# Will this change to a Trainium2 kernel pass its check?

The kernel runs 3 model parts in a row (bertl, mixerl, mpt1b) on the 8 cores of one Trainium2 chip. It is written with Tile and Bass and kept as a source tree under src/, which a build step joins into one file. The check builds it, runs it in the instruction-level simulator with the race detector on, and compares the outputs with a reference. The source before the change passes.

## The change

~~~diff
--- a/src/bertl/attention.py
+++ b/src/bertl/attention.py
@@ -58,12 +58,15 @@
         transpose_mix(k, self.mix, mixT, 1, 3)
         self.own = arena.sb("mixA", [P, CORES, PAIRS, RUN], BF16)
         releases = [mixerl_tokens.receive_channels(k), *ffn.receive(k)]
-        k.exchange.all_to_all((self.own, self.own[:]), (mixT, mixT[:]), "R p k S c -> S p R k c", releases)
+        k.exchange.opened.wait(k.nc.gpsimd)
+        self.arrival = k.exchange.all_to_all((self.own, self.own[:]), (mixT, mixT[:]), "R p k S c -> S p R k c", releases)
     def spread(self):
         nc, arena = self.k.nc, self.k.arena
         kept, rest = arena.sb("mixK", [P, KT, KEPT], BF16), arena.sb("mixR", [P, KT, REST], BF16)
         at = self.own[:].rearrange("p (b g) k c -> p b (g k) c", b=2)
+        self.arrival.wait(nc.vector, nc.scalar)
         nc.vector.tensor_copy(out=kept[:, :, :RUN], in_=at[:, 0])
         nc.vector.tensor_copy(out=kept[:, :, RUN:], in_=at[:, 1, :, : KEPT - RUN])
-        return kept, rest, nc.scalar.copy(out=rest[:], in_=at[:, 1, :, KEPT - RUN :])
+        nc.scalar.copy(out=rest[:], in_=at[:, 1, :, KEPT - RUN :])
+        return kept, rest
 
--- a/src/bertl/layer.py
+++ b/src/bertl/layer.py
@@ -4,23 +4,28 @@
 from src.bertl.ffn import Ffn
 from src.bertl.out import rows
 from src.common.arena import Banks
-def start(k, tables):
+from src.mixerl import tokens as mixerl_tokens
+from src.mpt1b import norm as mpt1b_norm
+def start(k):
     attention = Attention(k)
     attention.transposes()
     k.consts.make_columns(Banks(k.arena, [0, 1]))
     k.consts.scale_columns("bq", PAIRS, SCALE)
     attention.projections()
+    mpt1b_norm.prepare(k)
+    mixerl_tokens.prepare(k)
     attention.run()
-    k.stream.add_late()
+    k.stream.hold()
     parts = proj.begin(k)
-    k.warm.run(12, 0)
+    k.rows.spread(Banks(k.arena, (0, 1, 2, 3)))
+    k.warm.run(4, 0)
     hT, rest = proj.run(k, attention, parts)
     ffn = Ffn(k)
     ffn.share("kept", hT)
     ffn.up("kept", 0)
     ffn.share("rest", rest.to_features())
-    tables()
     ffn.up("kept", 1)
+    k.stream.issue(2)
     ffn.take_down()
     ffn.down_other("kept")
     total = ffn.down_own("kept", (0, 1))
--- a/src/bertl/out.py
+++ b/src/bertl/out.py
@@ -13,7 +13,7 @@
     halves = [slice(h * CHUNK, (h + 1) * CHUNK) for h in range(2)]
     stats.normalize(y[:count, halves[0]], total.half(0))
     stats.normalize_act(y[:count, halves[1]], total.half(1))
-    gain, bias = k.consts.rows["gm0"], k.consts.rows["bm0"]
+    gain, bias = k.rows["gm0"], k.rows["bm0"]
     for cols in halves:
         gain_bias_rows(k, y[:count, cols], y[:count, cols], gain[:count, cols], bias[:count, cols])
     return y, RowsOut(k, f"y0_{name}", count, D, k.outs[0], pieces)
--- a/src/bertl/plan.py
+++ b/src/bertl/plan.py
@@ -3,7 +3,7 @@
 from src.common.dims import D, KT
 from src.common.loads import deep_chunks, interleaved, wide_chunks
 from src.common.tokens import BLOCK, KEPT, REST
-SETS = (("kept", KEPT, "b.out"), ("rest", REST, "b.rest"))
+SETS = (("kept", KEPT, "b.down"), ("rest", REST, "b.rest"))
 BUFS = [
     *(Buf(f"xs{t}", D * 2, "b.load", "b.load") for t in range(TT)),
     Buf("xT", KT * BLOCK * 2, "b.load", "b.attn"),
@@ -25,10 +25,10 @@
     *(Buf(f"hid_{n}{i}", UNIT_TILES * t * 2, "b.proj", last) for n, t, last in SETS for i in range(2)),
     *(Buf(f"back_{n}", KT * t * 2, "b.proj", last) for n, t, last in SETS),
     *(Buf(f"{f}_{n}", KT * t * 2, "b.down", last) for n, t, last in SETS for f in ("forth", "zT")),
-    *(Buf(n, D * 2, "b.up", "b.rest") for n in ("gm0", "bm0")),
-    Buf("gb_rows", 4 * D * 2, "b.up", "b.up"),
+    *(Buf(n, D * 2, "b.proj", "m.up") for n in ("gm0", "bm0")),
+    Buf("packed_rows", 4 * D * 2, "b.load", "b.proj"),
     Buf("y_kept", D * 2, "b.out", "m.up"),
-    Buf("y_rest", D * 2, "b.rest", "m.up"),
+    Buf("y_rest", D * 2, "m.join", "m.up"),
 ]
 def loads(k):
     ins = k.ins
--- a/src/bertl/proj.py
+++ b/src/bertl/proj.py
@@ -3,7 +3,7 @@
 from src.common.loads import ROWS
 from src.common.norm import RowStats
 from src.common.tokens import KEPT, REST
-from src.common.transpose import gain_bias_features, to_features
+from src.common.transpose import to_features
 HALVES = [slice(h * CHUNK, (h + 1) * CHUNK) for h in range(2)]
 class Part:
     def __init__(self, k, name, banks, places):
@@ -14,7 +14,7 @@
     def begin(self):
         k, rows, x = self.k, self.rows, self.k.take(f"x_{self.name}")
         for ps, cols in zip(self.ps, HALVES):
-            k.nc.tensor.matmul(ps[:rows], lhsT=k.consts.ones[0:1, :rows], rhs=k.consts.rows["bo"][0:1, cols], start=True, stop=False)
+            k.nc.tensor.matmul(ps[:rows], lhsT=k.consts.ones[0:1, :rows], rhs=k.consts.singles["bo"][0:1, cols], start=True, stop=False)
             k.nc.tensor.matmul(ps[:rows], lhsT=k.consts.ident[:rows, :rows], rhs=x[:rows, cols], start=False, stop=False)
     def project(self, mix, w):
         for ps, cols in zip(self.ps, HALVES):
@@ -38,8 +38,7 @@
 def run(k, attention, parts):
     w = [k.stream.take("wo0.0"), k.stream.take("wo0.1")]
     kept, rest = parts
-    mix_kept, mix_rest, copied = attention.spread()
-    k.stream.resume(copied)
+    mix_kept, mix_rest = attention.spread()
     kept.project(mix_kept, w)
     kept.normalize()
     rest.project(mix_rest, w)
--- /dev/null
+++ b/src/common/arrival.py
@@ -0,0 +1,7 @@
+class Arrival:
+    def __init__(self, sem, count, tile):
+        self.sem, self.count, self.tile = sem, count, tile
+    def wait(self, *engines):
+        for engine in engines:
+            engine.wait_ge(self.sem, engine.to_reg(self.count), synchronizes=[engine.lower_ap(self.tile[:])])
+
--- a/src/common/consts.py
+++ b/src/common/consts.py
@@ -18,7 +18,7 @@
 )
 class Consts:
     def __init__(self, k):
-        self.k, self.where, self.tables, self.rows = k, {}, [], {}
+        self.k, self.where, self.tables, self.singles = k, {}, [], {}
         nc, arena = k.nc, k.arena
         self.ident = arena.sb("ident", [P, P], BF16)
         masks.make_identity(nc, self.ident[:])
@@ -58,19 +58,8 @@
     def column(self, name, k=0):
         t, at = self.where[name]
         return self.tables[t][:, at + k : at + k + 1]
-    def load_row(self, name, source, partitions=P):
-        n = self.k.ins[source].shape[0]
-        tile = self.k.arena.sb(name, [partitions, n], BF16)
-        view = self.k.ins[source][:].unsqueeze(0).broadcast_to([partitions, n])
-        load(self.k, self.k.tc.alloc_semaphore(f"row_{name}"), tile, [(tile[:], view)])
-        self.rows[name] = tile
-    def load_spread_rows(self, names):
-        self.packed = self.k.arena.sb("gb_rows", [1, len(names), 1024], BF16)
-        pieces = [(self.packed[:, i, :], self.k.ins[source][:].unsqueeze(0)) for i, (_, source) in enumerate(names)]
-        load(self.k, self.k.tc.alloc_semaphore("gb_rows"), self.packed, pieces)
-        self.spread = [name for name, _ in names]
-    def spread_rows(self):
-        for i, name in enumerate(self.spread):
-            self.rows[name] = self.k.arena.sb(name, [P, 1024], BF16)
-            self.k.nc.gpsimd.partition_broadcast(self.rows[name][:], self.packed[:, i, :])
+    def load_single(self, name, source):
+        tile = self.k.arena.sb(name, [1, self.k.ins[source].shape[0]], BF16)
+        load(self.k, self.k.tc.alloc_semaphore(f"row_{name}"), tile, [(tile[:], self.k.ins[source][:].unsqueeze(0))])
+        self.singles[name] = tile
 
--- a/src/common/exchange.py
+++ b/src/common/exchange.py
@@ -1,4 +1,5 @@
-from src.common.dims import CORES
+from src.common.arrival import Arrival
+from src.common.dims import BF16, CORES, P
 ARRIVALS = 2 * CORES
 class Exchange:
     def __init__(self, k):
@@ -8,13 +9,18 @@
         arrived = tc.alloc_semaphore(f"arrived{self.count}", fresh=True)
         sent = tc.alloc_semaphore(f"sent{self.count}", fresh=True)
         self.count += 1
-        done = {(arrived, ARRIVALS): [out[0]], (sent, pool.remote_dma_broadcast_local_sem_inc): [src[0], *releases]}
-        with tc.tile_critical(done=done):
+        with tc.tile_critical(done={(sent, pool.remote_dma_broadcast_local_sem_inc): [src[0], out[0], *releases]}):
             if releases:
                 pool.clobber_nop([pool.lower_ap(t[:]) for t in releases])
             pool.remote_dma_broadcast_einops(out[1], src[1], remote_sem=arrived, local_sem=sent, **word)
+        return Arrival(arrived, ARRIVALS, out[0])
+    def open(self):
+        arena = self.k.arena
+        out, src = (arena.sb("opening", [P, CORES, 2], BF16, part=i * CORES * 4) for i in range(2))
+        self.k.nc.gpsimd.memset(src[:], 0.0)
+        self.opened = self.all_to_all((out, out[:]), (src, src[:]), "R p S c -> S p R c")
     def all_to_all(self, out, src, pattern, releases=()):
-        self._broadcast(out, src, releases, rearrange=pattern)
+        return self._broadcast(out, src, releases, rearrange=pattern)
     def all_gather(self, out, src, pattern, releases=()):
-        self._broadcast(out, src, releases, repeat=pattern)
+        return self._broadcast(out, src, releases, repeat=pattern)
 
--- a/src/common/mlp.py
+++ b/src/common/mlp.py
@@ -25,8 +25,10 @@
         self.hid = [k.arena.sb(f"hid_{name}{i}", [P, units, self.tokens], BF16) for i in range(2)]
         self.back = k.arena.sb(f"back_{name}", [P, TILES, self.tokens], BF16)
     def swap(self):
-        self.k.pair.swap(self.other, self.hT, [self.back])
+        self.arrival = self.k.pair.swap(self.other, self.hT, [self.back])
     def up(self, which, chunks, bias, banks):
+        if which:
+            self.arrival.wait(self.k.nc.tensor)
         up(self.k, chunks, (self.hT, self.other)[which], self.hid[which], bias, banks)
     def down_other(self, chunks, banks):
         k = self.k
@@ -37,7 +39,7 @@
             else:
                 k.nc.vector.tensor_copy(out=part[:, m, :], in_=ps)
         down(k, chunks, self.hid[1], banks, copy)
-        k.pair.swap(self.back, part)
+        self.arrival = k.pair.swap(self.back, part)
     def down_own(self, chunks, banks, bias, sum_banks, residual=None):
         k = self.k
         out = k.arena.sb(f"zT_{self.name}", [P, TILES, self.tokens], BF16)
@@ -55,6 +57,7 @@
             total.add(out, m)
         return total
     def add_back(self, total):
+        self.arrival.wait(self.k.nc.tensor)
         for m in range(TILES):
             total.add(self.back, m, last=m % (TILES // 2) == TILES // 2 - 1)
 
--- a/src/common/pair.py
+++ b/src/common/pair.py
@@ -1,3 +1,4 @@
+from src.common.arrival import Arrival
 from src.common.cores import ARMS, rank_of, route
 ENGINES = 16
 class Pair:
@@ -8,10 +9,11 @@
         arrived = tc.alloc_semaphore(f"pair_arrived{self.count}", fresh=True)
         sent = tc.alloc_semaphore(f"pair_sent{self.count}", fresh=True)
         self.count += 1
-        with tc.tile_critical(done={(arrived, ENGINES): [out], (sent, ENGINES): [src, *releases]}):
+        with tc.tile_critical(done={(sent, ENGINES): [src, out, *releases]}):
             if releases:
                 pool.clobber_nop([pool.lower_ap(t[:]) for t in releases])
             for arm in pool.switch_core_id(n=ARMS):
                 pid, routing_id, mask = route(arm, rank_of(arm) ^ 1, ENGINES)
                 pool.remote_dma(out[:], src[:], arrived, sent, pid, routing_id, mask)
+        return Arrival(arrived, ENGINES, out)
 
--- a/src/common/root.py
+++ b/src/common/root.py
@@ -1,4 +1,5 @@
 from concourse import mybir
+from src.common.arrival import Arrival
 from src.common.cores import ARMS, rank_of, route
 from src.common.dims import CORES
 ENGINES = 8
@@ -17,8 +18,7 @@
         sync = self.k.nc.sync
         for arm in self.k.tc.SwitchCoreId([mybir.EngineType.SP], n=ARMS):
             if rank_of(arm) == 0:
-                whole = [sync.lower_ap(self.buffer[:])]
-                sync.wait_ge(self.arrived, sync.to_reg(CORES * ENGINES), synchronizes=whole)
+                Arrival(self.arrived, CORES * ENGINES, self.buffer).wait(sync)
                 for out, source in stores:
                     sync.dma_start(out=out, in_=source)
 
--- /dev/null
+++ b/src/common/rows.py
@@ -0,0 +1,24 @@
+from src.common.dims import BF16, CHUNK, F32, P
+from src.common.stream import load
+class Rows:
+    def __init__(self, k, sources):
+        self.k, self.sources, self.tiles = k, sources, {}
+    def load(self):
+        k = self.k
+        self.packed = k.arena.sb("packed_rows", [1, len(self.sources), 1024], BF16)
+        pieces = [(self.packed[:, i, :], k.ins[s][:].unsqueeze(0)) for i, s in enumerate(self.sources.values())]
+        load(k, k.tc.alloc_semaphore("packed_rows"), self.packed, pieces)
+    def spread(self, banks):
+        nc = self.k.nc
+        for i, name in enumerate(self.sources):
+            tile = self.tiles[name] = self.k.arena.sb(name, [P, 1024], BF16)
+            for h in range(2):
+                cols, ps = slice(h * CHUNK, (h + 1) * CHUNK), banks.tile([P, CHUNK], F32, "row")
+                nc.tensor.matmul(ps[:], lhsT=self.k.consts.ones[0:1, :], rhs=self.packed[:, i, cols], start=True, stop=True)
+                if h:
+                    nc.scalar.copy(out=tile[:, cols], in_=ps[:])
+                else:
+                    nc.vector.tensor_copy(out=tile[:, cols], in_=ps[:])
+    def __getitem__(self, name):
+        return self.tiles[name]
+
--- a/src/common/state.py
+++ b/src/common/state.py
@@ -10,6 +10,7 @@
     stream: object = None
     exchange: object = None
     pair: object = None
+    rows: object = None
     pid: object = None
     warm: object = None
     kept: dict = field(default_factory=dict)
--- a/src/common/stream.py
+++ b/src/common/stream.py
@@ -24,7 +24,8 @@
         self.used, self.tiles = deque(), {}
         self.issued = self.taken = 0
         self.held, self.gate = False, None
-    def issue(self, count=99):
+    def issue(self, count=99, after=None):
+        self.gate = after
         while count and self.free_slots and self.issued < len(self.loads):
             one, slot = self.loads[self.issued], self.free_slots.popleft()
             tile = self.k.arena.sb(f"ring{slot}", one.shape, BF16)
@@ -51,7 +52,4 @@
             self.issue()
     def hold(self):
         self.held = True
-    def resume(self, after=None):
-        self.held, self.gate = False, after
-        self.issue()
 
--- a/src/mixerl/channels.py
+++ b/src/mixerl/channels.py
@@ -5,11 +5,12 @@
 from src.common.tokens import KEPT
 from src.common.transpose import to_features
 from src.mixerl.tokens import EPS
-def join(k, y, t_in):
+def join(k, y, arrival):
     nc = k.nc
     x2 = k.arena.sb("x2", [KEPT, D], F32)
     stats = RowStats(k, KEPT, 2)
-    t, bias = t_in[:].rearrange("p r c -> p (r c)"), k.take("btd")
+    arrival.wait(nc.vector)
+    t, bias = arrival.tile[:].rearrange("p r c -> p (r c)"), k.take("btd")
     for half in range(2):
         cols = slice(half * CHUNK, (half + 1) * CHUNK)
         add = nc.vector.scalar_tensor_tensor(out=x2[:, cols], in0=t[:, cols], scalar=bias[:], in1=y[:KEPT, cols], op0=ALU.add, op1=ALU.add)
@@ -27,9 +28,10 @@
     nc = k.nc
     banks = Banks(k.arena, (2, 3, 4, 5, 6, 7))
     w = [k.stream.take(f"cup{u}.{a}") for u in range(2) for a in range(2)]
-    for which in range(2):
-        shared.up(which, w, "cup", banks)
-        fillers[which]()
+    shared.up(0, w, "cup", Banks(k.arena, (2, 3, 4, 5)))
+    fillers[0]()
+    shared.up(1, w, "cup", banks)
+    fillers[1]()
     k.stream.free(4)
     w = [k.stream.take(f"cdown{j}") for j in range(4)]
     shared.down_other(w, banks)
--- a/src/mixerl/layer.py
+++ b/src/mixerl/layer.py
@@ -2,8 +2,8 @@
 from src.common.outputs import RowsOut
 from src.common.tokens import KEPT, KEPT_PIECES
 from src.mixerl import channels, tokens
-def channel_mix(k, y, t_in, after_join, fillers):
-    x2, shared, first = channels.join(k, y, t_in)
+def channel_mix(k, y, arrival, after_join, fillers):
+    x2, shared, first = channels.join(k, y, arrival)
     after_join(first)
     y1, stats = channels.mlp(k, x2, shared, fillers)
     return y1, stats, RowsOut(k, "y1", KEPT, D, k.outs[1], KEPT_PIECES)
--- a/src/mixerl/plan.py
+++ b/src/mixerl/plan.py
@@ -4,10 +4,10 @@
 from src.common.stream import Load
 from src.common.tokens import KEPT, KEPT_PIECES, rows_of_all
 BUFS = [
-    *(Buf(n, D * 2, "b.up", "m.norm") for n in ("gt", "bt")),
-    Buf("btd", 2, "b.up", "m.join"),
-    Buf("wtd", 4 * 768 * 2, "b.up", "b.up"),
-    Buf("wtd_own", 4 * 768 * 2, "b.up", "m.tokens"),
+    *(Buf(n, D * 2, "b.proj", "m.norm") for n in ("gt", "bt")),
+    Buf("btd", 2, "b.load", "m.join"),
+    Buf("wtd", 4 * 768 * 2, "b.load", "b.attn"),
+    Buf("wtd_own", 4 * 768 * 2, "b.load", "m.tokens"),
     Buf("h0", D * 2, "m.norm", "m.tokens"),
     Buf("h0A", D * 2, "b.attn", "m.tokens"),
     Buf("gT", 4 * P * 2, "m.tokens", "m.tokens"),
--- a/src/mixerl/tokens.py
+++ b/src/mixerl/tokens.py
@@ -37,17 +37,19 @@
     stats.add(y[:KEPT])
     stats.finish(EPS)
     h = k.arena.sb("h0", [KEPT, D], BF16)
-    gain, bias = k.consts.rows["gt"], k.consts.rows["bt"]
+    gain, bias = k.rows["gt"], k.rows["bt"]
     for half in range(2):
         cols = slice(half * CHUNK, (half + 1) * CHUNK)
         stats.normalize(h[:, cols], y[:KEPT, cols])
         gain_bias_rows(k, h[:, cols], h[:, cols], gain[:KEPT, cols], bias[:KEPT, cols])
     out, t_in = k.take("h0A"), k.arena.sb("t_in", [KEPT, CORES, P], BF16)
-    k.exchange.all_to_all((out, out[:]), (h, h[:].rearrange("p (s c) -> p s c", s=CORES)), "R p S c -> S p R c", [t_in])
+    src = (h, h[:].rearrange("p (s c) -> p s c", s=CORES))
+    arrival = k.exchange.all_to_all((out, out[:]), src, "R p S c -> S p R c", [t_in])
     k.put(t_in=t_in)
-    return out
-def mix(k, h):
-    nc = k.nc
+    return arrival
+def mix(k, arrival):
+    nc, h = k.nc, arrival.tile
+    arrival.wait(nc.tensor)
     w = k.stream.take("wtu")
     gT = k.arena.sb("gT", [P, HT, P], BF16)
     banks = Banks(k.arena, [2, 3, 4, 5])
@@ -69,6 +71,6 @@
         else:
             nc.vector.tensor_copy(out=t_out[:, :4, :], in_=ps[:])
     t_in = k.take("t_in")
-    k.exchange.all_to_all((t_in, t_in[:]), (t_out, t_out[:]), "R p S c -> S p R c", [mpt1b_norm.receive_tokens(k), receive_other(k)])
-    return t_in
+    releases = [mpt1b_norm.receive_tokens(k), receive_other(k)]
+    return k.exchange.all_to_all((t_in, t_in[:]), (t_out, t_out[:]), "R p S c -> S p R c", releases)
 
--- a/src/mpt1b/layer.py
+++ b/src/mpt1b/layer.py
@@ -3,22 +3,26 @@
 from src.common.root import ToRoot
 from src.mpt1b import mlp, norm
 from src.mpt1b.plan import CHUNKS, TOKENS
+LAG = 2
 def run(k, y1, stats, folded, after_gather):
-    n = norm.gather(k, y1, stats)
-    after_gather(n)
+    arrival = norm.gather(k, y1, stats)
+    k.warm.run(12, 3)
+    after_gather(arrival)
+    arrival.wait(k.nc.tensor)
     banks = Banks(k.arena, (4, 5, 6, 7, 2, 3))
-    hid = mlp.up(k, folded.w, n, banks)
+    hid = mlp.up(k, folded.w, arrival.tile, banks)
     pick = k.take("pick")
     images = [ToRoot(k, f"y2_{c}", k.nc.dram_tensor(f"y2_image{c}", [TOKENS, CHUNK], BF16)) for c in range(CHUNKS)]
     w = [k.stream.take(f"tdown{j}") for j in range(4)]
     waiting = []
     for c in range(CHUNKS):
         waiting.append(mlp.down_chunk(k, c, w, hid, y1, pick, banks))
-        if c:
-            finish_chunk(k, c - 1, waiting[c - 1], images[c - 1])
-    finish_chunk(k, CHUNKS - 1, waiting[-1], images[-1])
-def finish_chunk(k, c, every, image):
-    y2 = mlp.reduce_chunk(k, c, every, c % 2)
+        if c >= LAG:
+            finish_chunk(k, c - LAG, waiting[c - LAG], images[c - LAG])
+    for c in range(CHUNKS - LAG, CHUNKS):
+        finish_chunk(k, c, waiting[c], images[c])
+def finish_chunk(k, c, arrival, image):
+    y2 = mlp.reduce_chunk(k, c, arrival, c % 2)
     image.send(image.buffer[:, :].rearrange("(t p) (s f) -> s p t f", p=P, s=CORES), y2, y2[:])
     image.stores([(k.outs[2][:, c * CHUNK : (c + 1) * CHUNK], image.buffer[:, :])])
 
--- a/src/mpt1b/mlp.py
+++ b/src/mpt1b/mlp.py
@@ -14,7 +14,7 @@
             self.w = [w[a] for a in sorted(w)]
         for t in tiles:
             lo, hi = (self.w[j // ROWS][:, j % ROWS, :] for j in (t, KT + t))
-            scaled = self.k.arena.sb("fold", [P, D], F32, part=t % 2 * 4 * D)
+            scaled = self.k.arena.sb("fold", [P, D], F32)
             nc.vector.tensor_scalar_mul(scaled[:], hi, column("gm", KT + t))
             nc.vector.scalar_tensor_tensor(out=lo, in0=lo, scalar=column("gm", t), in1=scaled[:], op0=ALU.mult, op1=ALU.add)
 def up(k, w, tokens, banks):
@@ -43,9 +43,10 @@
             k.nc.vector.tensor_copy(out=part[:, t, :], in_=ps[:])
     every = k.look("parts")[c]
     slices = part[:].rearrange("p t (s f) -> p t s f", s=CORES)
-    k.exchange.all_to_all((every, every[:]), (part, slices), "R p t S f -> S p R t f")
-    return every
-def reduce_chunk(k, c, every, bank):
+    return k.exchange.all_to_all((every, every[:]), (part, slices), "R p t S f -> S p R t f")
+def reduce_chunk(k, c, arrival, bank):
+    arrival.wait(k.nc.tensor)
+    every = arrival.tile
     ps = k.arena.ps(bank, [P, 2, SLICE], F32, "sum")
     accumulate(k, ps[:], [(k.consts.ident[:], every[:, r]) for r in range(CORES)])
     y2 = k.arena.sb(f"y2_{c}", [P, 2, SLICE], BF16)
--- a/src/mpt1b/norm.py
+++ b/src/mpt1b/norm.py
@@ -35,8 +35,6 @@
     nT = k.arena.sb("n3T", [P, KT, ODDS], BF16)
     nc.vector.tensor_copy(out=nT[:], in_=ps[:, :, 1 : 2 * ODDS : 2])
     every, parts = k.take("n3A"), [k.arena.sb(f"parts{c}", [P, CORES, 2, SLICE], BF16) for c in range(CHUNKS)]
-    k.exchange.all_gather((every, every[:]), (nT, nT[:]), "R p k c -> S p R k c", parts)
     k.put(parts=parts)
-    k.warm.run(14, 3)
-    return every
+    return k.exchange.all_gather((every, every[:]), (nT, nT[:]), "R p k c -> S p R k c", parts)
 
--- a/src/mpt1b/plan.py
+++ b/src/mpt1b/plan.py
@@ -8,12 +8,12 @@
 DOWN_ROWS = 2
 UP_ORDER = (0, 2, 1, 3)
 BUFS = [
-    Buf("pick", TOKENS * 2, "b.up", "t.down"),
-    Buf("pick_wide", TOKENS * 2 * 2, "b.up", "b.up"),
+    Buf("pick", TOKENS * 2, "b.load", "t.down"),
+    Buf("pick_wide", TOKENS * 2 * 2, "b.load", "b.load"),
     Buf("n3", D * 2, "t.norm", "t.norm"),
     Buf("n3T", KT * ODDS * 2, "t.norm", "t.norm"),
     Buf("n3A", KT * TOKENS * 2, "m.tokens", "t.up"),
-    Buf("fold", 2 * D * 4, "m.up", "m.down"),
+    Buf("fold", D * 4, "m.up", "m.down"),
     Buf("thid", KT * TOKENS * 2, "t.up", "t.down"),
     *(Buf(f"part{c}", 2 * CHUNK * 2, "t.down", "t.out") for c in range(CHUNKS)),
     *(Buf(f"parts{c}", 2 * CHUNK * 2, "t.norm", "t.out") for c in range(CHUNKS)),
--- a/src/schedule.py
+++ b/src/schedule.py
@@ -2,12 +2,13 @@
 from src.bertl import load_x
 from src.bertl import plan as bertl_plan
 from src.bertl.out import rows as bertl_rows
-from src.common.arena import Buf, open_arena
+from src.common.arena import Banks, Buf, open_arena
 from src.common.consts import Consts
 from src.common.dims import CHUNK_BYTES
 from src.common.exchange import Exchange
 from src.common.order import ENGINES
 from src.common.pair import Pair
+from src.common.rows import Rows
 from src.common.stages import STAGES
 from src.common.state import Kernel
 from src.common.stream import Stream
@@ -17,15 +18,16 @@
 from src.mixerl import plan as mixerl_plan
 from src.mixerl import tokens as mixerl_tokens
 from src.mpt1b import layer as mpt1b
-from src.mpt1b import norm as mpt1b_norm
 from src.mpt1b.mlp import Folded
 from src.mpt1b import plan as mpt1b_plan
-SLOTS, LATE_SLOTS = 12, 4
+SLOTS, LATE_SLOTS = 14, 4
+LATE_FROM = "b.out"
+ROWS = {"gm0": "bertl_g_m", "bm0": "bertl_b_m", "gt": "mixerl_g_t0", "bt": "mixerl_b_t0"}
 def common_bufs():
     first, last = STAGES[0], STAGES[-1]
     bufs = [Buf(f"ring{i}", CHUNK_BYTES, first, last) for i in range(SLOTS)]
-    bufs += [Buf(f"ring{SLOTS + i}", CHUNK_BYTES, "b.proj", last) for i in range(LATE_SLOTS)]
-    bufs += [Buf("ident", 256, first, last), Buf("ones", 256, first, last), Buf("zeros", 1024, first, last), Buf("col_rows", 512, first, first), Buf("minus_half", 4, first, last)]
+    bufs += [Buf(f"ring{SLOTS + i}", CHUNK_BYTES, LATE_FROM, last) for i in range(LATE_SLOTS)]
+    bufs += [Buf("ident", 256, first, last), Buf("ones", 256, first, last), Buf("zeros", 1024, first, last), Buf("opening", 64, first, last), Buf("col_rows", 512, first, first), Buf("minus_half", 4, first, last)]
     bufs += [Buf("col_table0", 512, first, last), Buf("col_table1", 512, first, last)]
     return bufs
 def run(tc, ins, outs):
@@ -38,45 +40,48 @@
         loads(k)
         layers(k)
 def loads(k):
-    k.consts = Consts(k)
+    k.consts, k.rows = Consts(k), Rows(k, ROWS)
     k.consts.load_columns()
-    k.pid = k.nc.sync.partition_id()
-    load_x.load_block(k, k.pid)
+    k.exchange.open()
+    pid = k.nc.sync.partition_id()
+    load_x.load_block(k, pid)
     k.stream.issue(3)
-    k.consts.load_row("bo", "bertl_b_o", 1)
-    load_x.load_own(k, k.pid)
+    k.consts.load_single("bo", "bertl_b_o")
+    k.rows.load()
+    load_x.load_own(k, pid)
+    k.stream.issue(6)
+    mixerl_tokens.load(k, pid)
     k.stream.issue()
-    k.stream.hold()
-def tables(k):
-    k.consts.load_spread_rows((("gm0", "bertl_g_m"), ("bm0", "bertl_b_m"), ("gt", "mixerl_g_t0"), ("bt", "mixerl_b_t0")))
-    mixerl_tokens.load(k, k.pid)
-    mpt1b_norm.prepare(k)
-    k.consts.spread_rows()
-    mixerl_tokens.prepare(k)
 def layers(k):
-    y, kept_out, ffn = bertl.start(k, lambda: tables(k))
-    k.stream.hold()
-    h = mixerl_tokens.scatter(k, y)
+    y, kept_out, ffn = bertl.start(k)
+    k.stream.add_late()
+    k.stream.issue(3)
+    arrival = mixerl_tokens.scatter(k, y)
     ffn.up("rest", 0)
     ffn.up("rest", 1)
     ffn.ups_done()
     ffn.down_other("rest")
-    t_in = mixerl_tokens.mix(k, h)
-    total = ffn.down_own("rest", (0, 1))
+    arrival = mixerl_tokens.mix(k, arrival)
+    total = ffn.down_own("rest", (6, 7), Banks(k.arena, (2, 3, 4, 5)))
     ffn.add_back("rest", total)
     k.stream.free(4)
-    y_rest, rest_out = bertl_rows(k, "rest", total)
+    arrival.wait(k.nc.gpsimd)
+    kept_out.send(y, y[:KEPT, :])
     def after_join(join):
-        k.stream.resume(join)
-        kept_out.send(y, y[:KEPT, :])
+        k.stream.issue(4, join)
+        y_rest, rest_out = bertl_rows(k, "rest", total)
         rest_out.send(y_rest, y_rest[:REST, :])
         kept_out.store()
         rest_out.store()
+        k.stream.issue(2)
     folded = Folded(k)
     fillers = [lambda: folded.fold(range(4)), lambda: folded.fold(range(4, 8))]
-    y1, stats, y1_out = mixerl.channel_mix(k, y, t_in, after_join, fillers)
-    def after_gather(n):
+    y1, stats, y1_out = mixerl.channel_mix(k, y, arrival, after_join, fillers)
+    def after_gather(arrival):
+        arrival.wait(k.nc.gpsimd)
         y1_out.send(y1, y1[:, :])
+        arrival.wait(k.nc.sync)
+        k.stream.issue()
         y1_out.store()
     mpt1b.run(k, y1, stats, folded, after_gather)
 
~~~

## Review

The diff moves lifetimes such as wtd, pick and gm0 between stage names like b.load and b.proj, and y_rest from b.rest to m.join. Where are the stages set, and at which lines does the code or a plan name them?

~~~text
$ grep -rnE 'STAGES|"b\.rest"|"m\.join"|Buf\(' src
src/mpt1b/plan.py:11:    Buf("pick", TOKENS * 2, "b.up", "t.down"),
src/mpt1b/plan.py:12:    Buf("pick_wide", TOKENS * 2 * 2, "b.up", "b.up"),
src/mpt1b/plan.py:13:    Buf("n3", D * 2, "t.norm", "t.norm"),
src/mpt1b/plan.py:14:    Buf("n3T", KT * ODDS * 2, "t.norm", "t.norm"),
src/mpt1b/plan.py:15:    Buf("n3A", KT * TOKENS * 2, "m.tokens", "t.up"),
src/mpt1b/plan.py:16:    Buf("fold", 2 * D * 4, "m.up", "m.down"),
src/mpt1b/plan.py:17:    Buf("thid", KT * TOKENS * 2, "t.up", "t.down"),
src/mpt1b/plan.py:18:    *(Buf(f"part{c}", 2 * CHUNK * 2, "t.down", "t.out") for c in range(CHUNKS)),
src/mpt1b/plan.py:19:    *(Buf(f"parts{c}", 2 * CHUNK * 2, "t.norm", "t.out") for c in range(CHUNKS)),
src/mpt1b/plan.py:20:    *(Buf(f"y2_{c}", 2 * SLICE * 2, "t.down", "t.out") for c in range(CHUNKS)),
src/bertl/plan.py:6:SETS = (("kept", KEPT, "b.out"), ("rest", REST, "b.rest"))
src/bertl/plan.py:8:    *(Buf(f"xs{t}", D * 2, "b.load", "b.load") for t in range(TT)),
src/bertl/plan.py:9:    Buf("xT", KT * BLOCK * 2, "b.load", "b.attn"),
src/bertl/plan.py:10:    *(Buf(f"{n}{i}", BLOCK * 2, "b.load", "b.attn") for n in ("qe", "qo", "ke", "ko") for i in range(2)),
src/bertl/plan.py:11:    Buf("v", TT * HEADS * HV * 2, "b.load", "b.attn"),
src/bertl/plan.py:12:    *(Buf(f"pt{i}", TT * BLOCK * 2, "b.attn", "b.attn") for i in range(2)),
src/bertl/plan.py:13:    Buf("mix", TT * 256 * 2, "b.qkv", "b.attn"),
src/bertl/plan.py:14:    Buf("mixT", 2 * BLOCK * 2, "b.attn", "b.proj"),
src/bertl/plan.py:15:    Buf("mixA", 2 * BLOCK * 2, "b.load", "b.proj"),
src/bertl/plan.py:16:    Buf("mixK", KT * KEPT * 2, "b.proj", "b.proj"),
src/bertl/plan.py:17:    Buf("mixR", KT * REST * 2, "b.proj", "b.proj"),
src/bertl/plan.py:18:    Buf("x_kept", D * 2, "b.load", "b.proj"),
src/bertl/plan.py:19:    Buf("x_rest", D * 2, "b.load", "b.proj"),
src/bertl/plan.py:20:    Buf("bo", D * 2, "b.load", "b.proj"),
src/bertl/plan.py:21:    Buf("n_kept", D * 2, "b.proj", "b.proj"),
src/bertl/plan.py:22:    Buf("n_rest", D * 2, "b.proj", "b.up"),
src/bertl/plan.py:23:    *(Buf(f"hT_{n}", KT * t * 2, "b.proj", last) for n, t, last in SETS),
src/bertl/plan.py:24:    *(Buf(f"other_{n}", KT * t * 2, "b.attn", last) for n, t, last in SETS),
src/bertl/plan.py:25:    *(Buf(f"hid_{n}{i}", UNIT_TILES * t * 2, "b.proj", last) for n, t, last in SETS for i in range(2)),
src/bertl/plan.py:26:    *(Buf(f"back_{n}", KT * t * 2, "b.proj", last) for n, t, last in SETS),
src/bertl/plan.py:27:    *(Buf(f"{f}_{n}", KT * t * 2, "b.down", last) for n, t, last in SETS for f in ("forth", "zT")),
src/bertl/plan.py:28:    *(Buf(n, D * 2, "b.up", "b.rest") for n in ("gm0", "bm0")),
src/bertl/plan.py:29:    Buf("gb_rows", 4 * D * 2, "b.up", "b.up"),
src/bertl/plan.py:30:    Buf("y_kept", D * 2, "b.out", "m.up"),
src/bertl/plan.py:31:    Buf("y_rest", D * 2, "b.rest", "m.up"),
src/schedule.py:11:from src.common.stages import STAGES
src/schedule.py:25:    first, last = STAGES[0], STAGES[-1]
src/schedule.py:26:    bufs = [Buf(f"ring{i}", CHUNK_BYTES, first, last) for i in range(SLOTS)]
src/schedule.py:27:    bufs += [Buf(f"ring{SLOTS + i}", CHUNK_BYTES, "b.proj", last) for i in range(LATE_SLOTS)]
src/schedule.py:28:    bufs += [Buf("ident", 256, first, last), Buf("ones", 256, first, last), Buf("zeros", 1024, first, last), Buf("col_rows", 512, first, first), Buf("minus_half", 4, first, last)]
(63 lines in all)
~~~

The list showed 63 matches and 40 lines; src/common/stages.py and src/mixerl/plan.py were cut off, so the stage order is unanswered. src/common/arena.py decides placement. How does it place and treat part= and sb names?

~~~text
$ cat -n src/common/arena.py | sed -n '1,80p'
1	from contextlib import contextmanager
2	from dataclasses import dataclass
3	import concourse.bass as bass
4	from src.common.dims import BANK, P
5	ALIGN = 64
6	SBUF_BYTES = 192 * 1024
7	@dataclass(frozen=True)
8	class Buf:
9	    name: str
10	    bytes: int
11	    first: str
12	    last: str
13	def pack(bufs, stages, limit=SBUF_BYTES):
14	    order = {s: i for i, s in enumerate(stages)}
15	    placed, offsets = [], {}
16	    for b in sorted(bufs, key=lambda b: (-(order[b.last] - order[b.first]), -b.bytes)):
17	        lo, hi = order[b.first], order[b.last]
18	        assert lo <= hi, b
19	        size = -(-b.bytes // ALIGN) * ALIGN
20	        taken = sorted((o, o + n) for o, n, f, l in placed if f <= hi and lo <= l)
21	        at = 0
22	        for start, end in taken:
23	            if at + size <= start:
24	                break
25	            at = max(at, end)
26	        assert at + size <= limit, f"SBUF plan is full: {b} at {at}; {report(placed, stages)}"
27	        assert b.name not in offsets, b.name
28	        placed.append((at, size, lo, hi))
29	        offsets[b.name] = at
30	    return offsets
31	def report(placed, stages):
32	    return {s: sum(n for _, n, f, l in placed if f <= i <= l) for i, s in enumerate(stages)}
33	class Arena:
34	    def __init__(self, sbuf, psum, bufs, stages):
35	        self.sbuf, self.psum = sbuf, psum
36	        self.sizes = {b.name: b.bytes for b in bufs}
37	        self.offsets = pack(bufs, stages)
38	        self.top = max(self.offsets[n] + self.sizes[n] for n in self.sizes)
39	    def sb(self, name, shape, dtype, part=0):
40	        size = 1
41	        for n in shape[1:]:
42	            size *= n
43	        size *= 4 if "32" in str(dtype) else 2
44	        assert part + size <= self.sizes[name], (name, part + size, self.sizes[name])
45	        return self.sbuf.tile(list(shape), dtype, offset=self.offsets[name] + part, name=name)
46	    def ps(self, bank, shape, dtype, name="ps"):
47	        return self.psum.tile(list(shape), dtype, offset=bank * BANK, name=f"{name}{bank}")
48	class Banks:
49	    def __init__(self, arena, banks, step=1):
50	        self.arena, self.banks, self.step, self.at = arena, banks, step, 0
51	    def tile(self, shape, dtype, name="ps"):
52	        bank = self.banks[self.at % len(self.banks)]
53	        self.at += 1
54	        return self.arena.ps(bank, shape, dtype, name)
55	@contextmanager
56	def open_arena(tc, bufs, stages):
57	    with tc.tile_pool(name="arena", bufs=1) as sbuf:
58	        with tc.tile_pool(name="banks", bufs=1, space=bass.MemoryType.PSUM) as psum:
59	            yield Arena(sbuf, psum, bufs, stages)
~~~

Which stage order does src/common/stages.py, imported by src/schedule.py line 11, give, so that y_rest from m.join and zT_kept to b.down can be placed in time?

~~~text
$ grep -rnE . src/common/stages.py
1:STAGES = (
2:    "b.load",
3:    "b.qkv",
4:    "b.attn",
5:    "b.proj",
6:    "b.up",
7:    "b.down",
8:    "b.out",
9:    "m.norm",
10:    "b.late",
11:    "m.tokens",
12:    "b.rest",
13:    "m.join",
14:    "m.up",
15:    "m.down",
16:    "t.norm",
17:    "t.up",
18:    "t.down",
19:    "t.out",
20:)
~~~

The list did not show the mixerl buffers, which the diff of src/mixerl/plan.py edits. What lifetimes do t_in, x2 and the other mixerl buffers have, beside y_rest from m.join, and which loads sit there?

~~~text
$ cat -n src/mixerl/plan.py | sed -n '1,50p'
1	from src.common.arena import Buf
2	from src.common.dims import CHUNK, CORES, D, KT, P
3	from src.common.loads import deep_chunks, wide_chunks
4	from src.common.stream import Load
5	from src.common.tokens import KEPT, KEPT_PIECES, rows_of_all
6	BUFS = [
7	    *(Buf(n, D * 2, "b.up", "m.norm") for n in ("gt", "bt")),
8	    Buf("btd", 2, "b.up", "m.join"),
9	    Buf("wtd", 4 * 768 * 2, "b.up", "b.up"),
10	    Buf("wtd_own", 4 * 768 * 2, "b.up", "m.tokens"),
11	    Buf("h0", D * 2, "m.norm", "m.tokens"),
12	    Buf("h0A", D * 2, "b.attn", "m.tokens"),
13	    Buf("gT", 4 * P * 2, "m.tokens", "m.tokens"),
14	    Buf("t_out", D * 2, "m.tokens", "m.join"),
15	    Buf("t_in", D * 2, "m.norm", "m.join"),
16	    Buf("x2", D * 4, "m.join", "m.down"),
17	    Buf("n2", D * 2, "m.join", "m.join"),
18	    Buf("h2T", KT * KEPT * 2, "m.join", "m.up"),
19	    Buf("h2_other", KT * KEPT * 2, "m.tokens", "m.up"),
20	    *(Buf(f"hid_mixer{i}", 16 * KEPT * 2, "m.join", "m.down") for i in range(2)),
21	    Buf("back_mixer", KT * KEPT * 2, "m.join", "m.down"),
22	    Buf("forth_mixer", KT * KEPT * 2, "m.down", "m.down"),
23	    Buf("zT_mixer", KT * KEPT * 2, "m.down", "m.down"),
24	    Buf("y1", D * 2, "m.down", "t.down"),
25	]
26	def loads(k):
27	    ins = k.ins
28	    wtu = ins["mixerl_w_tu0"]
29	    pieces = tuple(
30	        ((slice(first, first + n),), rows_of_all(wtu, n, base).rearrange("s i f -> i s f")) for first, n, base in KEPT_PIECES
31	    )
32	    return (
33	        [Load("wtu", (KEPT, CORES, CHUNK), pieces)]
34	        + wide_chunks("cup", ins["mixerl_w_c0up"])
35	        + deep_chunks("cdown", ins["mixerl_w_c0down"])
36	    )
~~~

The stages run b.load to t.out, b.late before m.tokens, and pack shares bytes by stage alone. Lifetimes h2_other m.tokens to m.up and back_mixer from m.join follow. The diff counts issues by hand: does take in src/common/stream.py find each load issued, and what does free do while held?

~~~text
$ cat -n src/common/stream.py | sed -n '1,60p'
1	from collections import deque
2	from dataclasses import dataclass
3	from concourse import mybir
4	from src.common.dims import BF16
5	DMA_INC = 16
6	WAIT = mybir.DependencyInfo(mybir.DependencyClass.Sync, mybir.DependencyReason.DATA)
7	@dataclass(frozen=True)
8	class Load:
9	    name: str
10	    shape: tuple
11	    pieces: tuple
12	def load(k, sem, tile, pieces, engine=None, after=None):
13	    engine = engine or k.nc.sync
14	    with k.tc.tile_critical(done={(sem, DMA_INC * len(pieces)): [tile]}) as section:
15	        for out, source in pieces:
16	            engine.dma_start(out=out, in_=source).then_inc(sem, DMA_INC)
17	    if after is not None:
18	        k.tc.add_manual_dep(section, after.ins.name, WAIT)
19	class Stream:
20	    def __init__(self, k, loads, slots, late):
21	        self.k, self.loads = k, list(loads)
22	        self.sems = [k.tc.alloc_semaphore(f"slot{i}") for i in range(slots + late)]
23	        self.free_slots, self.late = deque(range(slots)), range(slots, slots + late)
24	        self.used, self.tiles = deque(), {}
25	        self.issued = self.taken = 0
26	        self.held, self.gate = False, None
27	    def issue(self, count=99):
28	        while count and self.free_slots and self.issued < len(self.loads):
29	            one, slot = self.loads[self.issued], self.free_slots.popleft()
30	            tile = self.k.arena.sb(f"ring{slot}", one.shape, BF16)
31	            load(self.k, self.sems[slot], tile, [(tile[where], source) for where, source in one.pieces], after=self.gate)
32	            self.tiles[self.issued], self.gate = tile, None
33	            self.used.append(slot)
34	            self.issued += 1
35	            count -= 1
36	    def take(self, name):
37	        assert self.loads[self.taken].name == name, (self.loads[self.taken].name, name)
38	        tile = self.tiles[self.taken]
39	        self.taken += 1
40	        return tile
41	    def ahead(self, name):
42	        return next(self.tiles[i] for i in range(self.taken, self.issued) if self.loads[i].name == name)
43	    def free(self, count=1):
44	        for _ in range(count):
45	            self.free_slots.append(self.used.popleft())
46	        if not self.held:
47	            self.issue()
48	    def add_late(self):
49	        self.free_slots.extend(self.late)
50	        if not self.held:
51	            self.issue()
52	    def hold(self):
53	        self.held = True
54	    def resume(self, after=None):
55	        self.held, self.gate = False, after
56	        self.issue()
~~~

The mixerl plan gives t_in m.norm to m.join and x2 from m.join. Total of rest now stays in banks 6 and 7 across join. Which banks, tiles and engines does src/mixerl/channels.py join use?

~~~text
$ cat -n src/mixerl/channels.py | sed -n '1,55p'
1	from src.common.arena import Banks
2	from src.common.dims import ALU, BF16, CHUNK, D, F32, KT, P
3	from src.common.mlp import Shared
4	from src.common.norm import RowStats
5	from src.common.tokens import KEPT
6	from src.common.transpose import to_features
7	from src.mixerl.tokens import EPS
8	def join(k, y, t_in):
9	    nc = k.nc
10	    x2 = k.arena.sb("x2", [KEPT, D], F32)
11	    stats = RowStats(k, KEPT, 2)
12	    t, bias = t_in[:].rearrange("p r c -> p (r c)"), k.take("btd")
13	    for half in range(2):
14	        cols = slice(half * CHUNK, (half + 1) * CHUNK)
15	        add = nc.vector.scalar_tensor_tensor(out=x2[:, cols], in0=t[:, cols], scalar=bias[:], in1=y[:KEPT, cols], op0=ALU.add, op1=ALU.add)
16	        stats.add(x2[:, cols])
17	    stats.finish(EPS, shift=True)
18	    n = k.arena.sb("n2", [KEPT, D], BF16)
19	    stats.normalize(n[:, :CHUNK], x2[:, :CHUNK])
20	    stats.normalize_act(n[:, CHUNK:], x2[:, CHUNK:])
21	    hT = k.arena.sb("h2T", [P, KT, KEPT], BF16)
22	    to_features(k, hT, n, KEPT, (0, 1), "gc", "bc")
23	    shared = Shared(k, "mixer", hT, k.take("h2_other"), 16, act_only=True)
24	    shared.swap()
25	    return x2, shared, add
26	def mlp(k, x2, shared, fillers):
27	    nc = k.nc
28	    banks = Banks(k.arena, (2, 3, 4, 5, 6, 7))
29	    w = [k.stream.take(f"cup{u}.{a}") for u in range(2) for a in range(2)]
30	    for which in range(2):
31	        shared.up(which, w, "cup", banks)
32	        fillers[which]()
33	    k.stream.free(4)
34	    w = [k.stream.take(f"cdown{j}") for j in range(4)]
35	    shared.down_other(w, banks)
36	    total = shared.down_own(w, banks, "cdown", (0, 1))
37	    shared.add_back(total)
38	    k.stream.free(4)
39	    y1 = k.arena.sb("y1", [KEPT, D], BF16)
40	    stats = RowStats(k, KEPT, 2)
41	    for h in range(2):
42	        cols = slice(h * CHUNK, (h + 1) * CHUNK)
43	        nc.vector.tensor_tensor(out=y1[:, cols], in0=x2[:, cols], in1=total.half(h), op=ALU.add)
44	        stats.add(y1[:, cols])
45	    return y1, stats
~~~

Stage pick_wide is now b.load alone, though the diff calls mpt1b_norm.prepare after attention.projections. Where in src/mpt1b/norm.py is pick_wide allocated and read?

~~~text
$ cat -n src/mpt1b/norm.py | sed -n '1,45p'
1	import concourse.bass as bass
2	from src.common.dims import ALU, BF16, CHUNK, CORES, D, KT, P
3	from src.common.tokens import KEPT, ODD_PIECES, ODDS
4	from src.common.transpose import transpose_tiles
5	from src.mpt1b.plan import CHUNKS, SLICE, TOKENS
6	EPS = 1e-5
7	def prepare(k):
8	    nc = k.nc
9	    pick = k.arena.sb("pick", [KEPT, TOKENS], BF16)
10	    pid = nc.gpsimd.partition_id()
11	    for first, n, base in ODD_PIECES:
12	        span, room = CORES * n, (CORES - 1) * n
13	        wide = k.arena.sb("pick_wide", [KEPT, room + span], BF16)
14	        nc.gpsimd.memset(wide[:], 0.0)
15	        for op, fill, at, step, channel in (
16	            (ALU.not_equal, 1.0, 2 * (first - room) + 1, 2, -1),
17	            (ALU.is_ge, 0.0, -2 * first, 0, 1),
18	            (ALU.is_ge, 0.0, 2 * (first + n) - 1, 0, -1),
19	        ):
20	            nc.gpsimd.affine_select(out=wide[:], in_=wide[:], compare_op=op, fill=fill, base=at, pattern=[[step, room + span]], channel_multiplier=channel)
21	        nc.gpsimd.tensor_copy(out=pick[:, base : base + span], in_=wide[:, bass.ds(room - pid * n, span)])
22	    k.put(pick=pick)
23	def receive_tokens(k):
24	    tile = k.arena.sb("n3A", [P, CORES, KT, ODDS], BF16)
25	    k.put(n3A=tile)
26	    return tile
27	def gather(k, y1, stats):
28	    nc = k.nc
29	    stats.finish(EPS, shift=True)
30	    n = k.arena.sb("n3", [KEPT, D], BF16)
31	    stats.normalize(n[:, :CHUNK], y1[:, :CHUNK])
32	    stats.normalize_act(n[:, CHUNK:], y1[:, CHUNK:])
33	    ps = k.arena.ps(2, [P, KT, KEPT], BF16, "n3")
34	    transpose_tiles(k, ps, n, KEPT, range(KT))
35	    nT = k.arena.sb("n3T", [P, KT, ODDS], BF16)
36	    nc.vector.tensor_copy(out=nT[:], in_=ps[:, :, 1 : 2 * ODDS : 2])
37	    every, parts = k.take("n3A"), [k.arena.sb(f"parts{c}", [P, CORES, 2, SLICE], BF16) for c in range(CHUNKS)]
38	    k.exchange.all_gather((every, every[:]), (nT, nT[:]), "R p k c -> S p R k c", parts)
39	    k.put(parts=parts)
40	    k.warm.run(14, 3)
41	    return every
~~~

Stage names wtd b.load to b.attn and btd b.load to m.join also move in the diff. Which tiles, banks and engines do load, prepare, scatter and mix in src/mixerl/tokens.py use?

~~~text
$ cat -n src/mixerl/tokens.py | sed -n '1,76p'
1	from src.common.arena import Banks
2	from src.common.dims import ACT, BF16, CHUNK, CORES, D, F32, P
3	from src.common.linear import accumulate
4	from src.common.norm import RowStats, gain_bias_rows
5	from src.common.stream import load as stream_load
6	from src.common.tokens import KEPT, KEPT_PIECES, rows_of_one
7	from src.mpt1b import norm as mpt1b_norm
8	EPS = 1e-6
9	HT = 4
10	def receive_channels(k):
11	    tile = k.arena.sb("h0A", [KEPT, CORES, P], BF16)
12	    k.put(h0A=tile)
13	    return tile
14	def receive_other(k):
15	    tile = k.arena.sb("h2_other", [P, D // P, KEPT], BF16)
16	    k.put(h2_other=tile)
17	    return tile
18	def load(k, pid):
19	    raw = k.arena.sb("wtd", [P, HT, 768], BF16)
20	    stream_load(k, k.tc.alloc_semaphore("wtd"), raw, [(raw[:], k.ins["mixerl_w_td0"].rearrange("(k p) n -> p k n", p=P))])
21	    bias = k.arena.sb("btd", [KEPT, 1], BF16)
22	    column = k.ins["mixerl_b_td0"][:].unsqueeze(1)
23	    pieces = [(bias[first : first + n, :], rows_of_one(column, n, base, pid)) for first, n, base in KEPT_PIECES]
24	    stream_load(k, k.tc.alloc_semaphore("btd"), bias, pieces)
25	    k.put(wtd_raw=raw, btd=bias)
26	def prepare(k):
27	    nc, arena = k.nc, k.arena
28	    raw = k.take("wtd_raw")
29	    own = arena.sb("wtd_own", [P, HT, CORES, KEPT], BF16)
30	    for h in range(HT):
31	        for first, n, base in KEPT_PIECES:
32	            picked = raw[:, h, base : base + CORES * n].rearrange("p (s i) -> p s i", i=n)
33	            nc.gpsimd.tensor_copy(out=own[:, h, :, first : first + n], in_=picked)
34	    k.put(wtd=own)
35	def scatter(k, y):
36	    stats = RowStats(k, KEPT, 2)
37	    stats.add(y[:KEPT])
38	    stats.finish(EPS)
39	    h = k.arena.sb("h0", [KEPT, D], BF16)
40	    gain, bias = k.consts.rows["gt"], k.consts.rows["bt"]
41	    for half in range(2):
42	        cols = slice(half * CHUNK, (half + 1) * CHUNK)
43	        stats.normalize(h[:, cols], y[:KEPT, cols])
44	        gain_bias_rows(k, h[:, cols], h[:, cols], gain[:KEPT, cols], bias[:KEPT, cols])
45	    out, t_in = k.take("h0A"), k.arena.sb("t_in", [KEPT, CORES, P], BF16)
46	    k.exchange.all_to_all((out, out[:]), (h, h[:].rearrange("p (s c) -> p s c", s=CORES)), "R p S c -> S p R c", [t_in])
47	    k.put(t_in=t_in)
48	    return out
49	def mix(k, h):
50	    nc = k.nc
51	    w = k.stream.take("wtu")
52	    gT = k.arena.sb("gT", [P, HT, P], BF16)
53	    banks = Banks(k.arena, [2, 3, 4, 5])
54	    for m in range(HT):
55	        ps = banks.tile([P, P], F32, "tu")
56	        accumulate(k, ps[:], [(w[:, r, m * P : (m + 1) * P], h[:, r, :]) for r in range(CORES)])
57	        nc.scalar.activation(out=gT[:, m, :], in_=ps[:], func=ACT.Gelu_apprx_tanh, bias=k.consts.column("btu", m))
58	    k.stream.free()
59	    wtd = k.take("wtd")
60	    t_out = k.arena.sb("t_out", [KEPT, CORES, P], BF16)
61	    banks = Banks(k.arena, [6, 7])
62	    for half in range(2):
63	        ps = banks.tile([KEPT, 4, P], F32, "td")
64	        for i in range(4):
65	            s = 4 * half + i
66	            accumulate(k, ps[:, i, :], [(wtd[:, m, s, :], gT[:, m, :]) for m in range(HT)])
67	        if half:
68	            nc.scalar.copy(out=t_out[:, 4:, :], in_=ps[:])
69	        else:
70	            nc.vector.tensor_copy(out=t_out[:, :4, :], in_=ps[:])
71	    t_in = k.take("t_in")
72	    k.exchange.all_to_all((t_in, t_in[:]), (t_out, t_out[:]), "R p S c -> S p R c", [mpt1b_norm.receive_tokens(k), receive_other(k)])
73	    return t_in
~~~

The tokens, norm, channels and stream files show pick_wide allocated in prepare, join reading t_in on nc.vector with banks 0 and 1, and take reading tiles[taken], a KeyError if unissued. Which lines count loads, takes, frees, chunk sizes and allocate mix, pt and the banks?

~~~text
$ grep -rnE 'stream\.(take|ahead|free|issue|hold|resume|add_late)|chunks\(|Load\(|interleaved\(|range\(.*(CHUNK|ROWS|n)|^(ROWS|DEEP|WIDE|UNIT|CHUNK|KT|DOWN)|\.free\(|loads\(k\)|"mix"|pt\{|banks =' src
src/mpt1b/norm.py:37:    every, parts = k.take("n3A"), [k.arena.sb(f"parts{c}", [P, CORES, 2, SLICE], BF16) for c in range(CHUNKS)]
src/mpt1b/layer.py:9:    banks = Banks(k.arena, (4, 5, 6, 7, 2, 3))
src/mpt1b/layer.py:12:    images = [ToRoot(k, f"y2_{c}", k.nc.dram_tensor(f"y2_image{c}", [TOKENS, CHUNK], BF16)) for c in range(CHUNKS)]
src/mpt1b/layer.py:13:    w = [k.stream.take(f"tdown{j}") for j in range(4)]
src/mpt1b/layer.py:15:    for c in range(CHUNKS):
src/mpt1b/mlp.py:13:            w = {a: self.k.stream.ahead(f"tup0.{a}") for a in UP_ORDER}
src/mpt1b/mlp.py:23:        k.stream.take(f"tup0.{a}")
src/mpt1b/mlp.py:28:            out = hid[:, i, base : base + CORES * n].rearrange("p (r c) -> p r c", c=n)
src/mpt1b/mlp.py:30:    k.stream.free(len(w))
src/mpt1b/plan.py:7:CHUNKS = 2 * D // CHUNK
src/mpt1b/plan.py:8:DOWN_ROWS = 2
src/mpt1b/plan.py:18:    *(Buf(f"part{c}", 2 * CHUNK * 2, "t.down", "t.out") for c in range(CHUNKS)),
src/mpt1b/plan.py:19:    *(Buf(f"parts{c}", 2 * CHUNK * 2, "t.norm", "t.out") for c in range(CHUNKS)),
src/mpt1b/plan.py:20:    *(Buf(f"y2_{c}", 2 * SLICE * 2, "t.down", "t.out") for c in range(CHUNKS)),
src/mpt1b/plan.py:22:def loads(k):
src/mpt1b/plan.py:23:    up = wide_chunks("tup", k.ins["mpt1b_w_up"])
src/mpt1b/plan.py:24:    return [up[a] for a in UP_ORDER] + deep_chunks("tdown", k.ins["mpt1b_w_down"], DOWN_ROWS)
src/bertl/proj.py:39:    w = [k.stream.take("wo0.0"), k.stream.take("wo0.1")]
src/bertl/proj.py:42:    k.stream.resume(copied)
src/bertl/proj.py:48:    k.stream.free(2)
src/bertl/mix.py:29:        src = ps[:, base : base + CORES * n].rearrange("p (s i) -> p s i", i=n)
src/bertl/config.py:11:UNIT_TILES = 2048 // P
src/bertl/layer.py:14:    k.stream.add_late()
src/bertl/plan.py:12:    *(Buf(f"pt{i}", TT * BLOCK * 2, "b.attn", "b.attn") for i in range(2)),
src/bertl/plan.py:13:    Buf("mix", TT * 256 * 2, "b.qkv", "b.attn"),
src/bertl/plan.py:33:def loads(k):
src/bertl/plan.py:35:    first = [interleaved(f"w{n}", ins[f"bertl_w_{n}"]) for n in ("k", "q", "v")]
src/bertl/plan.py:36:    return first + wide_chunks("wo", ins["bertl_w_o"]) + wide_chunks("wup", ins["bertl_w_up"]) + deep_chunks("wdown", ins["bertl_w_down"])
src/bertl/attention.py:18:        take = self.k.stream.take
src/bertl/attention.py:29:        pt = self.k.arena.sb(f"pt{odd}", [P, TT, BLOCK], BF16)
src/bertl/attention.py:34:        self.mix = arena.sb("mix", [P, TT, HEADS * 64], BF16)
src/bertl/attention.py:43:        k.stream.free(3)
src/bertl/ffn.py:13:        self.banks = Banks(k.arena, (2, 3, 4, 5, 6, 7))
src/bertl/ffn.py:14:        self.w_up = [k.stream.take(f"wup{u}.{a}") for u in range(2) for a in range(2)]
src/bertl/ffn.py:22:        self.k.stream.free(4)
src/bertl/ffn.py:24:        self.w_down = [self.k.stream.take(f"wdown{j}") for j in range(4)]
src/bertl/scores.py:12:        self.k, self.bufs, self.pair, self.banks = k, bufs, pair, banks
src/bertl/scores.py:42:        nc.scalar.activation(out=out[:, t, :].rearrange("p (i n) -> p i n", i=2), in_=ps[:, :, :HALF], func=ACT.Exp)
src/bertl/qkv.py:10:        transpose_tiles(k, ps, xs[t], P, range(KT), interleaved=True)
src/bertl/qkv.py:44:        accumulate(k, ps[:], [(xT[:, kt, t * P : (t + 1) * P], w[:, kt, :].rearrange("p (h e) -> p h e", h=HEADS)) for kt in range(KT)])
(87 lines in all)
~~~

The list does not show the order of the projection, attention and mix tiles. In src/bertl/attention.py, when are mix, pt and mixT allocated relative to projections(), which the diff now follows with prepare writing pick_wide?

~~~text
$ cat -n src/bertl/attention.py | sed -n '1,72p'
1	from src.bertl import ffn
2	from src.bertl.config import HEADS, PAIRS, TT
3	from src.bertl.mix import MixHead, transpose_mix
4	from src.bertl.qkv import Values, project_qk, qk_buffers, transpose_x
5	from src.bertl.scores import Maxima, weight_units
6	from src.common.arena import Banks
7	from src.common.dims import BF16, CORES, KT, P
8	from src.common.order import emit, weave
9	from src.common.tokens import BLOCK, KEPT, REST, RUN
10	from src.mixerl import tokens as mixerl_tokens
11	class Attention:
12	    def __init__(self, k):
13	        self.k, self.bufs, self.values = k, qk_buffers(k), Values(k)
14	        self.single, self.heads = Banks(k.arena, [6, 7]), {}
15	    def transposes(self):
16	        self.xT = transpose_x(self.k, self.k.take("xs"), Banks(self.k.arena, [2, 3, 4, 5]))
17	    def projections(self):
18	        take = self.k.stream.take
19	        self.w = {"k": take("wk"), "q": take("wq"), "v": take("wv")}
20	        for name in "kq":
21	            for i in range(2):
22	                self._project(name, 0, i, True)
23	    def _project(self, name, pair, i, both=False):
24	        project_qk(self.k, self.xT, self.w[name], self.bufs, pair, name, i, self.single, both)
25	    def _values(self, *tiles):
26	        return [lambda t=t: self.values.tile(self.xT, self.w["v"], t, self.single) for t in tiles]
27	    def _weights(self, head, banks):
28	        pair, odd = divmod(head, 2)
29	        pt = self.k.arena.sb(f"pt{odd}", [P, TT, BLOCK], BF16)
30	        self.heads[head] = MixHead(self.k, pt, self.values.v, head, self.mix, odd)
31	        return weight_units(self.k, self.bufs, pair, odd, pt, banks)
32	    def run(self):
33	        k, arena = self.k, self.k.arena
34	        self.mix = arena.sb("mix", [P, TT, HEADS * 64], BF16)
35	        three = Banks(arena, [0, 2, 4])
36	        first, second = (Maxima(k, self.bufs, pair, three) for pair in range(PAIRS))
37	        fillers = [lambda name=name, i=i: self._project(name, 1, i) for name in "kq" for i in range(2)]
38	        weave([lambda t=t: first.tile(t) for t in range(TT)], fillers + self._values(0, 1))
39	        first.negate()
40	        second.tile(0)
41	        emit(*self._values(2), lambda: first.place(0, 6), *self._values(3), lambda: first.place(1, 7), *self._values(4))
42	        weave(self._weights(0, Banks(arena, [6])), [lambda t=t: second.tile(t) for t in range(1, TT)])
43	        k.stream.free(3)
44	        second.negate()
45	        two = Banks(arena, [4, 6])
46	        units = self._weights(1, two)
47	        emit(*units[:2])
48	        second.place(0, 2)
49	        second.place(1, 3)
50	        weave(units[2:], self.heads[0].units())
51	        weave(self._weights(2, two), self.heads[1].units())
52	        units = self._weights(3, two)
53	        emit(*units[:2])
54	        mixT = arena.sb("mixT", [P, PAIRS, CORES, RUN], BF16)
55	        transpose_mix(k, self.mix, mixT, 0, 2)
56	        weave(units[2:], self.heads[2].units())
57	        emit(*self.heads[3].units())
58	        transpose_mix(k, self.mix, mixT, 1, 3)
59	        self.own = arena.sb("mixA", [P, CORES, PAIRS, RUN], BF16)
60	        releases = [mixerl_tokens.receive_channels(k), *ffn.receive(k)]
61	        k.exchange.all_to_all((self.own, self.own[:]), (mixT, mixT[:]), "R p k S c -> S p R k c", releases)
62	    def spread(self):
63	        nc, arena = self.k.nc, self.k.arena
64	        kept, rest = arena.sb("mixK", [P, KT, KEPT], BF16), arena.sb("mixR", [P, KT, REST], BF16)
65	        at = self.own[:].rearrange("p (b g) k c -> p b (g k) c", b=2)
66	        nc.vector.tensor_copy(out=kept[:, :, :RUN], in_=at[:, 0])
67	        nc.vector.tensor_copy(out=kept[:, :, RUN:], in_=at[:, 1, :, : KEPT - RUN])
68	        return kept, rest, nc.scalar.copy(out=rest[:], in_=at[:, 1, :, KEPT - RUN :])
~~~

Attention allocates mix and pt inside run, after prepare, and the ring takes resolve by the issue counts. Open: SBUF space with 18 slots at b.out and packed_rows, wtd, wtd_own crossing b.attn; banks of Part against banks 0 to 3. What are the dimensions, Part banks and down_own arguments?

~~~text
$ grep -rnE '^(BLOCK|KEPT|REST|RUN|ODDS|CHUNK_BYTES|TT|HV|HEADS|P|D|KT|CHUNK|SLICE|TOKENS|CORES|RUNS|TILES|BANK|KEPT_PIECES)\b.* = |Part\(|down_own\(|add_back\(|sum_banks|\.swap\(|\.run\([0-9]' src
src/mpt1b/norm.py:40:    k.warm.run(14, 3)
src/mpt1b/plan.py:5:TOKENS = CORES * ODDS
src/mpt1b/plan.py:6:SLICE = CHUNK // CORES
src/main.py:3:HEADS = ("core_b", "hbm")
src/bertl/proj.py:34:    parts = [Part(k, "kept", (4, 5), (0, 1)), Part(k, "rest", (6, 7), (2, 3))]
src/bertl/config.py:5:HEADS = 4
src/bertl/config.py:8:HV = HD + 1
src/bertl/config.py:9:TT = BLOCK // P
src/bertl/layer.py:16:    k.warm.run(12, 0)
src/bertl/layer.py:26:    total = ffn.down_own("kept", (0, 1))
src/bertl/layer.py:27:    ffn.add_back("kept", total)
src/bertl/ffn.py:18:        self.sets[name].swap()
src/bertl/ffn.py:27:    def down_own(self, name, sum_banks, banks=None):
src/bertl/ffn.py:29:        return part.down_own(self.w_down, banks or self.banks, "bdown", sum_banks, part.hT)
src/bertl/ffn.py:30:    def add_back(self, name, total):
src/bertl/ffn.py:31:        self.sets[name].add_back(total)
src/schedule.py:65:    total = ffn.down_own("rest", (0, 1))
src/schedule.py:66:    ffn.add_back("rest", total)
src/common/tokens.py:2:BLOCK = 640
src/common/tokens.py:3:RUN = 80
src/common/tokens.py:5:KEPT = 96
src/common/tokens.py:6:REST = OWN - KEPT
src/common/tokens.py:7:ODDS = 32
src/common/tokens.py:9:KEPT_PIECES = (*RUN_PIECES, (RUN, 16, BLOCK))
src/common/dims.py:6:CORES = 8
src/common/dims.py:8:P = 128
src/common/dims.py:9:D = 1024
src/common/dims.py:10:KT = D // P
src/common/dims.py:11:BANK = 2048
src/common/dims.py:13:CHUNK = 512
src/common/dims.py:14:CHUNK_BYTES = 8192
src/common/mlp.py:5:TILES = 8
src/common/mlp.py:28:        self.k.pair.swap(self.other, self.hT, [self.back])
src/common/mlp.py:40:        k.pair.swap(self.back, part)
src/common/mlp.py:41:    def down_own(self, chunks, banks, bias, sum_banks, residual=None):
src/common/mlp.py:44:        total = TokenSum(k, self.tokens, sum_banks)
src/common/mlp.py:57:    def add_back(self, total):
src/mixerl/channels.py:24:    shared.swap()
src/mixerl/channels.py:36:    total = shared.down_own(w, banks, "cdown", (0, 1))
src/mixerl/channels.py:37:    shared.add_back(total)
~~~

The lines gave BLOCK 640, KEPT 96, CHUNK_BYTES 8192, Part banks (4, 5) and (6, 7) with places (0, 1) and (2, 3), and down_own's sum_banks and banks. The Part banks miss Rows.spread's 0 to 3; the places and the sum banks (0, 1) of the kept set do not. Where does the library declare and use synchronizes?

~~~text
$ grep -rnE synchronizes lib/concourse
(library or docs, not printed)
~~~

The grep pointed to declarations and uses of synchronizes in lib/concourse; whether wait_ge with synchronizes orders the listed tile for later readers stays open. What does the check report for the changed kernel?

## Verdict

1. The change replaces arrival-based completion of received tiles by sent-based completion plus Arrival.wait on the reading engines, moves stages, and counts weight loads by hand.
2. Readers: join reads t_in on nc.vector (channels.py:12-15) after its wait; mix reads h0A in matmuls; spread waits on vector and scalar, its copying engines.
3. Reuse: the t_in exchange releases n3A and h2_other, and the h0 exchange releases t_in (tokens.py:46, 72). Shared.swap releases back (mlp.py:28). Each partner sends later, on data from that exchange.
4. Space: pack (arena.py:13-30) shares bytes by stage. At b.attn the lifetimes crossing it sum to about 192.7 KB in thousands, under 196608; with 18 slots, m.tokens stays lower. y_rest from m.join matches its allocation in after_join. pick_wide is written before run allocates mix (attention.py:34).
5. Banks: the Part banks are 4 to 7, Rows.spread uses 0 to 3, and so do the places of Part. Rest totals hold 6 and 7; join uses 0 and 1, and the first mixer up uses 2 to 5.
6. Loads: 14, then 3, 2, 3, 4, 2 and the last 2 give 30, each issued before its take. The slot freed in mix is not reissued before down_own, since held stays true.
7. The heaviest risk is a reader scheduled ahead of its wait. The effect of synchronizes was not read, so this is open; it likely orders the tile. Full queue order was also not read. The outcome is likely a pass.

Forecast: passes.

## The check

~~~text
tile_stack_bertl_mixerl_mpt1b.py: 42 modules, 1398 lines
Relative error of output 0 in the simulator: 4.709e-03
Relative error of output 1 in the simulator: 5.954e-03
Relative error of output 2 in the simulator: 6.782e-03
1 passed
~~~

## What the pass rests on

The check passed with three relative errors below 7e-03. The safety of early release of received tiles rests on Arrival.wait. The wait on nc.tensor in mix of src/mixerl/tokens.py stands before the printed matmul reads of h0A. What does the check report when that wait is absent?

In the changed kernel the exchange section releases h0A on its local sent count, so nothing in that section stands for the arrival of the other cores' parts. The wait on nc.tensor in mix, for 2 * CORES = 16 increments of arrived, is what holds back the matmuls that read h[:, r, :]. Without it those matmuls are free to read h0A while remote writes are still under way, so the check should stop at a read of bytes not yet written through h0A, or at a race between a remote write and that read.

~~~diff
--- a/src/mixerl/tokens.py
+++ b/src/mixerl/tokens.py
@@ -49,7 +49,6 @@
     return arrival
 def mix(k, arrival):
     nc, h = k.nc, arrival.tile
-    arrival.wait(nc.tensor)
     w = k.stream.take("wtu")
     gT = k.arena.sb("gT", [P, HT, P], BF16)
     banks = Banks(k.arena, [2, 3, 4, 5])
~~~

The build likely succeeds and the run fails at a matmul of mix reading h0A, most likely as a bad read with the message on uninitialized or conflicting bytes, otherwise as a RaceCondition on h0A.

~~~text
tile_stack_bertl_mixerl_mpt1b.py: 42 modules, 1397 lines
E   concourse.bass_interp.WorkerRaceCondition: Worker process crashed during simulation: 1 (exit code 1), 2 (exit code 1), 3 (exit code 1), 4 (exit code 1), 5 (exit code 1), 6 (exit code 1), 7 (exit code 1), 8 (exit code 1)
E   Worker 1 raised bass_rust.RaceCondition: Multi-core race on h0A_878: prior op issued by core 0, current op issued by core 0 (detected on core 0)
E   READ(h0A_878) without proper synchronization with prior op WRITE(h0A_878) that updates arrived2 to 4, but this READ only waited on arrived2 >= 0.
E   Prior Instruction I-4840 :  PL RemoteDMABroadcastHostgenTriggerAnt wait:S[DVE_88]>=104 out=[dt.bfloat16@h0A_878_set:[[1024, 96], [1, 1024]]] in=[dt.bfloat16@h0_4829_set:[[1024, 96], [1, 1024]]] contiguous_bytes=256 remote_sem=143 remote_sem_name=arrived2 local_sem_update=SyncUpdate(sync_type='semaphore', id=144, ant_name='sent2', update_mode='sem-add-imm', update_value=16, update_reg=None) src_stride_d=256 src_stride_i=262144 src_stride_j=0 dst_stride_s=256 dst_stride_i=262144 dst_stride_j=0 dim_i=96 dim_j=1 dst_shared=False cce=0 cce_dtype=0 replica_group_size=8 port_peer_only=False  layer=timed_kernel
E   Current Instruction I-6341 :  PE Matmult wait:S[DVE_88]>=107 out=[dt.float32@tu2_6340_set:[[128, 128], [1, 128]]] in=[dt.bfloat16@h0A_878_set:[[1024, 96], [1, 128]], dt.bfloat16@ring13_272_set:[[4096, 96], [1, 128]]] start_tensor_calc=True stop_tensor_calc=False tile_size=(128, 128) tile_position=(0, 0) ldweights=False  layer=timed_kernel
E   Prior WRITE AP: PhysicalAccessPattern(ap=[[1024, 96], [1, 128]], offset=0, dtype=dt.bfloat16, dynamic_ap_info=None, memref='h0A_878', memsetref='h0A_878_set', shape_register=None, bass_ap=None)
E   Current READ AP: PhysicalAccessPattern(ap=[[1024, 96], [1, 128]], offset=0, dtype=dt.bfloat16, dynamic_ap_info=None, memref='h0A_878', memsetref='h0A_878_set', shape_register=None, bass_ap=None)
E   Shadow view of prior WRITE:1219
E   Shadow view of current READ:1219
E   Prior Instruction Traceback:
E     File "test_sim_stack_bertl_mixerl_mpt1b.py", line 1161, in test_tile_stack_bertl_mixerl_mpt1b
E       _rtest()
E     File "test_sim_stack_bertl_mixerl_mpt1b.py", line 867, in test_tile_stack_bertl_mixerl_mpt1b
E       _ret = tile_stack_bertl_mixerl_mpt1b_kernel(tc, ins, outs)
E     File "src/main.py:23, in tile_stack_bertl_mixerl_mpt1b_kernel
E       schedule__run(tc, ins, outs)
E     File "src/schedule.py:41, in schedule__run
E       schedule__layers(k)
E     File "src/schedule.py:59, in schedule__layers
E       arrival = mixerl_tokens__scatter(k, y)
E     File "src/mixerl/tokens.py:47, in mixerl_tokens__scatter
E       arrival = k.exchange.all_to_all((out, out[:]), src, "R p S c -> S p R c", [t_in])
E     File "src/common/exchange.py:23, in all_to_all
E       return self._broadcast(out, src, releases, rearrange=pattern)
E     File "src/common/exchange.py:15, in _broadcast
E       pool.remote_dma_broadcast_einops(out[1], src[1], remote_sem=arrived, local_sem=sent, **word)
E     File "concourse/bass.py", line 830, in remote_dma_broadcast_einops
E   Current Instruction Traceback:
E     File "test_sim_stack_bertl_mixerl_mpt1b.py", line 1161, in test_tile_stack_bertl_mixerl_mpt1b
E       _rtest()
E     File "test_sim_stack_bertl_mixerl_mpt1b.py", line 867, in test_tile_stack_bertl_mixerl_mpt1b
E       _ret = tile_stack_bertl_mixerl_mpt1b_kernel(tc, ins, outs)
E     File "src/main.py:23, in tile_stack_bertl_mixerl_mpt1b_kernel
E       schedule__run(tc, ins, outs)
E     File "src/schedule.py:41, in schedule__run
E       schedule__layers(k)
E     File "src/schedule.py:64, in schedule__layers
E       arrival = mixerl_tokens__mix(k, arrival)
E     File "src/mixerl/tokens.py:57, in mixerl_tokens__mix
...
E     File "src/common/linear.py:5, in common_linear__accumulate
E       k.nc.tensor.matmul(out, lhsT=lhsT, rhs=rhs, start=i == 0, stop=i == len(pairs) - 1)
E   caused by RuntimeError: in instruction I-6341: OpDebugInfo(OpDebugInfoData { op_name: None, tensorizer_id: None, filename: Some("tile_stack_bertl_mixerl_mpt1b.py"), lineno: Some(490), bass_funcname: Some("common_linear__accumulate"), kernel_name: Some("test_tile_stack_bertl_mixerl_mpt1b:timed_kernel"), 
E   (The other workers' errors are in this exception's `raised`, and on stderr.)
1 failed
~~~

## Why

In src/common/exchange.py the section before the change listed h0A under arrived, with a count of 16; the changed section lists it under sent alone. The arrival is now awaited by arrival.wait(nc.tensor) in mix of src/mixerl/tokens.py, ahead of the matmuls that read h0A. With that line removed, the run stopped with a RaceCondition: a PE Matmult read h0A_878 having waited only on arrived2 >= 0, while the prior write updates arrived2 to 4. That isolates this one wait; the other waits, the SBUF placement, the banks and the load counts were borne out only together, by the pass. For h0A, the check passed where the arrival count stood before the matmul reads, through the section's done= or through an explicit wait, and failed in the run that had neither.

Read before the verdict: src/common/arena.py:1-80, src/mixerl/plan.py:1-50, src/common/stream.py:1-60, src/mixerl/channels.py:1-55, src/mpt1b/norm.py:1-45, src/mixerl/tokens.py:1-76, src/bertl/attention.py:1-72.
